# Will this change to a Trainium2 kernel pass its check?

The kernel runs 4 model parts in a row (deberta, fastc, griffin, zamba) on the 8 cores of one Trainium2 chip. It is written with Tile and Bass and kept as a source tree under src/, which a build step joins into one file. The check builds it, runs it in the instruction-level simulator with the race detector on, and compares the outputs with a reference. The source before the change passes.

## The change

~~~diff
--- a/src/common/kit.py
+++ b/src/common/kit.py
@@ -2,6 +2,7 @@
 from src.common.exchange import Window
 BF, F32 = mybir.dt.bfloat16, mybir.dt.float32
 AF, ALU = mybir.ActivationFunctionType, mybir.AluOpType
+ROOT = AF.Abs_reciprocal_sqrt
 ds = bass.ds
 class Kit:
     def __init__(self, tc, ins, outs):
--- a/src/common/norms.py
+++ b/src/common/norms.py
@@ -1,16 +1,19 @@
 from src.common import warm
 from src.common.arena import Span
-from src.common.kit import AF, ALU, F32
+from src.common.kit import AF, ALU, F32, ROOT
 CHUNK = 256
 WARM_BANK, WARM = 3, 9
 def spans(first, last):
     return [Span("ln_stats", 24 * 3, first, last, copies=2), Span("ln_mv", 8, first, last, copies=2), Span("ln_rstd", 4, first, last, copies=2)]
-def rstd_of(k, var, n, eps, scale=1.0):
+def rstd_of(k, var, n, eps, scale=1.0, on_act=True):
     nc, r = k.nc, k.sb("ln_rstd", [128, 1], F32)
-    nc.vector.tensor_scalar(out=r[:n], in0=var, scalar1=scale, scalar2=eps, op0=ALU.mult, op1=ALU.add)
-    nc.gpsimd.tensor_tensor(out=r[:n], in0=r[:n], in1=k["neghalf"][:n], op=ALU.pow)
+    if on_act:
+        nc.scalar.activation(out=r[:n], in_=var, func=ROOT, bias=k[f"eps{eps}"][:n], scale=scale)
+    else:
+        nc.vector.tensor_scalar(out=r[:n], in0=var, scalar1=scale, scalar2=eps, op0=ALU.mult, op1=ALU.add)
+        nc.gpsimd.tensor_tensor(out=r[:n], in0=r[:n], in1=k["neghalf"][:n], op=ALU.pow)
     return r[:n]
-def layer_stats(k, x, eps, parts=(), add=None, dummies=WARM, jobs=0):
+def layer_stats(k, x, eps, parts=(), add=None, dummies=WARM, jobs=0, on_act=True):
     k.idle(jobs, True)
     warm.keep(k, WARM_BANK, dummies)
     n, width = x.shape
@@ -22,7 +25,7 @@
         for at in range(lo, hi, CHUNK):
             k.nc.vector.bn_stats(out=st[:n, at // CHUNK, :], in_=x[:, at : at + CHUNK])
     k.nc.vector.bn_aggr(out=mv[:n], in_=st[:n].rearrange("p a b -> p (a b)"))
-    return mv[:n, 0:1], rstd_of(k, mv[:n, 1:2], n, eps)
+    return mv[:n, 0:1], rstd_of(k, mv[:n, 1:2], n, eps, on_act=on_act)
 def normalize(k, out, x, mean, rstd):
     k.nc.vector.tensor_scalar(out=out, in0=x, scalar1=mean, scalar2=rstd, op0=ALU.subtract, op1=ALU.mult)
 def affine(k, out, between, x, mean, rstd, gain, bias):
--- a/src/common/rms.py
+++ b/src/common/rms.py
@@ -1,6 +1,5 @@
 from src.common.arena import Span
-from src.common.kit import AF, ALU, BF, F32
-ROOT = AF.Abs_reciprocal_sqrt
+from src.common.kit import AF, ALU, BF, F32, ROOT
 def spans(prefix, n, first, last, factors=1, wide=1, sums=1):
     return [Span(f"{prefix}_sq", 2 * n * wide, first, last, copies=2), Span(f"{prefix}_ss", 4 * n, first, last, copies=sums),
             Span(f"{prefix}_rms", 4 * n // 128, first, last, copies=sums), Span(f"{prefix}_rb", 4 * n, first, last, copies=factors)]
--- a/src/deberta/mlp.py
+++ b/src/deberta/mlp.py
@@ -1,5 +1,5 @@
 from src.common import norms
-from src.common.kit import AF, F32
+from src.common.kit import AF, F32, ROOT
 from src.common.matmul import pieces
 from src.common.mlp import CHUNK, Block, feed_forward
 from src.deberta.config import D, EPS, KD, KF, NEXT, OWN
@@ -10,8 +10,7 @@
     def up(kt, c):
         return k.stream.get(f"d_up{c // 2}")[:, kt, c % 2 * CHUNK : (c % 2 + 1) * CHUNK]
     block = Block("d_up", up, [k.stream.get(f"d_up{i}") for i in range(3)], lambda m: k.stream.get(f"d_down{m // 8}")[:, m % 8, :], KD, KF, AF.Gelu_apprx_tanh, k["d_bups"], (k["d_ba"], k["d_bdown"]))
-    feed_forward(k, block, parts, hT, hid, (2, 3, 6), (4, 5), between)
-    k.table(AF.Silu)
+    feed_forward(k, block, parts, hT, hid, (2, 3, 6), (4, 5), lambda: (k.table(ROOT), between()))
     k.stream.advance("d.end")
     y, n, y0 = k.sb("d_y2", [OWN, D], F32), k.sb("d_n2", [OWN, D], F32), k.sb("y0", [OWN, D])
     meanwhile()
--- a/src/deberta/output.py
+++ b/src/deberta/output.py
@@ -1,6 +1,6 @@
 from src.common import norms
 from src.common.arena import Banks
-from src.common.kit import ALU, F32, ds
+from src.common.kit import AF, ALU, F32, ds
 from src.common.matmul import narrow, pieces
 from src.deberta.config import D, EPS, KD, OWN
 def run(k):
@@ -18,5 +18,6 @@
     hT = k.sb("d_hT", [128, KD, OWN])
     cols = k["d_cols_"]
     norms.turn_affine(k, Banks(k, [4, 5]), n[:], hT, lambda i: cols.at("ga", i), lambda i: cols.at("ba", i))
+    k.table(AF.Gelu_apprx_tanh)
     nc.vector.tensor_tensor(out=k.sb("d_x1", [OWN, D], F32)[:], in0=n[:], in1=k["d_ga"][:], op=ALU.mult)
 
--- a/src/fastc/attention.py
+++ b/src/fastc/attention.py
@@ -26,9 +26,6 @@
         nc.gpsimd.tensor_copy(out=out[(slice(None), *dst)], in_=out[(slice(None), *src)])
     k.window.post("mix", out[:].rearrange("p s t -> p (s t)"), rearrange="R (a b) (S t) -> S (R b) a t", sizes={"b": RUN})
     k.stream.advance("f.out", k["f_mixr"][0:1, 0, 0:16])
-    nc.gpsimd.tensor_copy(out=k.sb("tick", [1, 16])[:], in_=k["f_mixr"][0:1, 0, 0:16])
-    k.window.deliver(k["y0"][:])
-    k.stream.start_aside("g_yu")
     k.table(AF.Sigmoid)
     warm.keep(k, 3, 14)
 
--- a/src/fastc/conv.py
+++ b/src/fastc/conv.py
@@ -6,7 +6,9 @@
 def gated(k):
     nc, cols, w = k.nc, k["f_cols_"], k.stream.get("f_pw1")
     n, hT = k.sb("f_n", [WIN, D]), k.sb("f_hT", [128, KD, WIN])
-    mean, rstd = norms.layer_stats(k, k["f_x2"][:], EPS, dummies=11)
+    mean, rstd = norms.layer_stats(k, k["f_x2"][:], EPS, dummies=11, on_act=False)
+    k.window.deliver(k["y0"][:])
+    k.stream.start_aside("g_yu")
     norms.normalize(k, n[:], k["f_x2"][:], mean, rstd)
     norms.turn_affine(k, Banks(k, [4, 5]), n[:], hT, lambda f: cols.at("g_c", f), lambda f: cols.at("b_c", f), order=k["f_perm"][:])
     sig, uT = k.sb("f_sig", [128, KD, WIN], F32), k.sb("f_uT", [128, KD, WIN])
@@ -27,12 +29,11 @@
 def run(k):
     nc, cols = k.nc, k["f_cols_"]
     uT = gated(k)
-    k.stream.start_aside("g_ri")
     ps = k.ps(0, [128, D], F32)
     for f in range(KD):
         accumulate(nc, ps[:OWN, f * 128 : (f + 1) * 128], [(uT[:, f, j : j + OWN], k["f_diag"][:, j, f, :]) for j in range(TAPS)])
     n, sT = k.sb("f_n", [OWN, D]), k.sb("f_sT", [128, KD, OWN])
-    mean, rstd = norms.layer_stats(k, ps[:OWN], EPS)
+    mean, rstd = norms.layer_stats(k, ps[:OWN], EPS, on_act=False)
     banks = Banks(k, [4, 5])
     for lo in range(0, KD, 2):
         def silu(_, turned, lo=lo):
--- a/src/fastc/ffn.py
+++ b/src/fastc/ffn.py
@@ -4,14 +4,14 @@
 from src.common.matmul import pieces
 from src.common.mlp import CHUNK, Block, feed_forward
 from src.fastc.config import D, EPS, KD, KF, OWN
-def block(k, i, x, row, out, between, meanwhile=None, jobs=0, dummies=0):
+def block(k, i, x, row, out, between, meanwhile, jobs=0, dummies=0, on_act=True):
     nc, cols = k.nc, k["f_cols_"]
     n, hT, hid = k.sb("f_n", [OWN, D]), k.sb("f_hT", [128, KD, OWN]), k.sb(f"f_hid{i}", [128, KF, OWN])
-    mean, rstd = norms.layer_stats(k, x, EPS, dummies=dummies, jobs=jobs)
+    mean, rstd = norms.layer_stats(k, x, EPS, dummies=dummies, jobs=jobs, on_act=on_act)
     norms.normalize(k, n[:], x, mean, rstd)
     norms.turn_affine(k, Banks(k, [4, 5]), n[:], hT, lambda f: cols.at(f"g_f{i}", f), lambda f: cols.at(f"b_f{i}", f))
-    if meanwhile:
-        meanwhile()
+    k.table(AF.Silu)
+    meanwhile()
     parts = pieces(k, (0,), OWN, D)
     def up(kt, c):
         return k.stream.get(f"f_up{i}{c // 2}")[:, kt, c % 2 * CHUNK : (c % 2 + 1) * CHUNK]
@@ -21,5 +21,5 @@
 def first(k, between, meanwhile):
     block(k, 1, k["y0"][:, :D], k["f_bf1"], k.sb("f_x1", [128, D], F32)[:OWN], between, meanwhile, dummies=4)
 def second(k, between):
-    block(k, 2, k["f_x3"][:], k["f_bf2"], k.sb("f_x4", [OWN, D], F32)[:], between, jobs=4)
+    block(k, 2, k["f_x3"][:], k["f_bf2"], k.sb("f_x4", [OWN, D], F32)[:], between, lambda: k.stream.start_aside("g_ri"), jobs=4, on_act=False)
 
--- a/src/fastc/qkv.py
+++ b/src/fastc/qkv.py
@@ -1,6 +1,6 @@
 from src.common import norms, warm
 from src.common.arena import Banks
-from src.common.kit import ALU, F32, ds
+from src.common.kit import AF, ALU, F32, ds
 from src.common.matmul import accumulate
 from src.common.softmax import Job
 from src.common.stream import Bundle
@@ -51,6 +51,7 @@
     return Job(0, groups, out=[("act", lambda: k.nc.scalar.copy(out=va[:], in_=ps[:, : 6 * HD].rearrange("p (t e) -> p t e", t=6)))])
 def run(k, meanwhile):
     gather(k)
+    k.table(AF.Exp)
     edges(k)
     prepare(k)
     meanwhile()
--- a/src/griffin/inproj.py
+++ b/src/griffin/inproj.py
@@ -15,7 +15,6 @@
     norms.turn(k, Banks(k, [6]), y1[:], KB, evac)
     k.window.post("h", y1T[:].rearrange("p k t j -> p k (t j)"), repeat="R p k f -> S p k (R f)")
     nc.scalar.activation(out=sq[:], in_=y1[:], func=AF.Square, accum_out=ss[:OWN, 0:1])
-    k.idle(3, True)
     rstd = norms.rstd_of(k, ss[:OWN, 0:1], OWN, EPS, 1.0 / BLOCK)
     ps, row = k.ps(7, [128, OWN], F32), k.sb("g_row", [1, OWN], F32)
     nc.tensor.matmul(ps[:1], lhsT=rstd, rhs=k["ident32"][:OWN, :OWN], start=True, stop=True)
--- a/src/schedule.py
+++ b/src/schedule.py
@@ -1,8 +1,8 @@
 from contextlib import ExitStack
-from src.common import consts, export, mlp, rms, warm
+from src.common import consts, export, mlp, warm
 from src.common.arena import Arena, Banks
 from src.common.counts import CountSets
-from src.common.kit import AF, Kit
+from src.common.kit import AF, ROOT, Kit
 from src.common.stream import Stream
 from src.deberta import attention as d_attention
 from src.deberta import inputs as d_inputs
@@ -44,6 +44,7 @@
 def build_griffin(k):
     k["g_cols_"].build(k, 4)
     g_inputs.build(k)
+    k.table(ROOT)
 def build_zamba(k):
     k["z_cols_"].build(k, 6)
     z_inputs.build(k)
@@ -52,7 +53,7 @@
     d_qkv.first(k)
     d_attention.run(k)
     k.rank("scalar")
-    k.table(AF.Gelu_apprx_tanh)
+    k.table(ROOT)
     f_inputs.patterns(k)
     f_inputs.spread_tables(k)
     d_output.run(k)
@@ -70,24 +71,23 @@
     f_ffn.first(k, lambda: build_griffin(k), behind_norm)
     f_qkv.run(k, lambda: build_zamba(k))
     f_attention.run(k)
-    export.store(k, 0, y0)
     f_output.run(k)
     f_conv.run(k)
+    export.store(k, 0, y0)
     z_inputs.fold_weights(k)
     k.t["y1_root"] = y1 = export.rows(k, 1, 96, 512)
     g_inproj.expect(k, y1)
-    f_ffn.second(k, lambda: g_inputs.fold_weights(k))
+    f_ffn.second(k, lambda: (g_inputs.fold_weights(k), k.table(ROOT)))
     f_tail.run(k)
 def griffin(k):
     g_inproj.gather(k)
     g_inproj.prepare(k)
     z_inputs.build_rest(k)
-    k.idle(9, True)
-    warm.keep(k, 4, 3)
+    k.idle(12, True)
     g_inproj.residual(k)
+    parts = [g_inproj.project(k, half) for half in range(2)]
     k.window.deliver(k["y1"][:])
     export.store(k, 1, k["y1_root"])
-    parts = [g_inproj.project(k, half) for half in range(2)]
     k.idle(4)
     g_channels.expect(k, **z_inproj.destinations(k))
     k.table(AF.Exp)
@@ -96,7 +96,7 @@
     for send in sends[0]:
         send()
     sends.append(g_recurrent.scan(k, 1, sums[1], *parts[1]))
-    k.table(rms.ROOT)
+    k.table(ROOT)
     warm.keep(k, 3, 8)
     g_output.send_squares(k, 0, g_output.project(k, 0, 10))
     for send in sends[1]:
@@ -107,7 +107,7 @@
     squares = []
     hiddens[0].gated(lambda: squares.append(g_output.project(k, 1, 0)))
     g_output.send_squares(k, 1, squares[0])
-    k.table(rms.ROOT)
+    k.table(ROOT)
     hiddens[0].down()
     hiddens[1].norm()
 def zamba(k):
@@ -115,7 +115,7 @@
     last = k["g_hiddens"][1]
     last.product(0, 0)
     last.gated(lambda: None)
-    k.table(rms.ROOT)
+    k.table(ROOT)
     z_inproj.prepare(k)
     g_mlp.finish(k, 0)
     z_inproj.gather(k)
@@ -145,7 +145,7 @@
     z_output.project(k, 0, mixes[0][1])
     for t in range(2):
         z_output.send_squares(k, t, squares[t])
-    k.table(rms.ROOT)
+    k.table(ROOT)
     z_output.project(k, 1, mixes[1][1])
     k.window.deliver(g_mlp.rows(k, 1)[:], 1)
     export.store(k, 2, y2[1], 256)
--- a/src/zamba/inputs.py
+++ b/src/zamba/inputs.py
@@ -30,6 +30,9 @@
 def build(k):
     cols = k["z_cols_"]
     gains(k, "z_gains", 2 * KB, lambda i: cols.at("g_a", i))
+    neg = k.sb("z_negA", [HEADS, 1], F32)
+    k.nc.scalar.activation(out=neg[:], in_=cols.at("a_log"), func=AF.Exp)
+    k.nc.vector.tensor_scalar(out=neg[:], in0=neg[:], scalar1=-1.0, scalar2=None, op0=ALU.mult)
 def build_rest(k):
     nc, cols = k.nc, k["z_cols_"]
     nc.vector.tensor_copy(out=k.sb("z_skip", [128, HEADS], F32)[:], in_=k["z_skip16"][:])
@@ -37,9 +40,6 @@
     diag = k.sb("z_diag", [128, TILES, TAPS, 128])
     for i in range(TILES):
         diagonals(k, diag[:, i], 128, lambda j: cols.at(f"taps{i}", j), 0.5)
-    neg = k.sb("z_negA", [HEADS, 1], F32)
-    nc.scalar.activation(out=neg[:], in_=cols.at("a_log"), func=AF.Exp)
-    nc.vector.tensor_scalar(out=neg[:], in0=neg[:], scalar1=-1.0, scalar2=None, op0=ALU.mult)
 def fold_weights(k):
     wf = k.sb("z_wf", [128, KB, COLS])
     def part(at, n):
--- a/src/zamba/plan.py
+++ b/src/zamba/plan.py
@@ -10,7 +10,7 @@
     out = [
         s("z_h", KB * ROW, "g.proj", "z.ssd"), s("z_ss8", 2 * ROW, "g.proj", "z.proj"), s("z_x", 2 * ROW, "z.proj", "z.out"), s("z_wf", KB * COLS * 2, "f.ffn2", "z.ssd"), s("z_gains", 2 * KB * 256, "f.qkv", "g.out"),
         s("z_diag", TAPS * TILES * 256, "g.in", "z.conv"), s("z_mask", 256, "d.end", "z.ssd"), s("z_sel", HEADS * 256, "d.end", "z.ssd"), s("z_run3", ROW, "d.end", "z.ssd"), s("z_dskip", HEADS * 256, "g.in", "z.ssd"), s("z_one", 4 * TOKENS, "d.end", "z.ssd"),
-        s("z_negA", 4, "g.in", "z.ssd"), s("z_skip", 4 * HEADS, "g.in"), s("z_dtw", 2 * KB * HEADS * 2, "d.mlp", "z.in"), s("z_skip16", 2 * HEADS, "d.out", "g.in"),
+        s("z_negA", 4, "f.qkv", "z.ssd"), s("z_skip", 4 * HEADS, "g.in"), s("z_dtw", 2 * KB * HEADS * 2, "d.mlp", "z.in"), s("z_skip16", 2 * HEADS, "d.out", "g.in"),
         s("z_gz", 2 * HEADS * ROW, "z.conv", "z.ssd"), s("z_gzo", 2 * HEADS * ROW, "z.conv", "z.ssd"), s("z_t", 2 * ROW, "z.conv", copies=3), s("z_th", 2 * ROW, "z.conv", copies=3), s("z_ct", 2 * ROW, "z.proj", "z.conv", copies=3), s("z_rest", 2 * ROW, "z.proj", "z.conv"), s("z_mid", ROW, "z.proj", "z.conv"), s("z_u", TILES * (TOKENS + PAD + 1) * 2, "z.in", "z.conv"),
         s("z_uc", TILES * ROW, "z.proj", "z.ssd"), s("z_dt", 2 * ROW, "z.proj", "z.ssd", copies=4), s("z_run", 64, "z.proj", "z.ssd"),
         s("z_G", 384 * 2, "z.conv", "z.ssd"), s("z_fade", HEADS * 384 * 2, "z.conv", "z.ssd"), s("z_link", HEADS * 384 * 2, "z.conv", "z.ssd"),
~~~

## Review

The change moves window deliveries, stream side loads, activation tables and exports. How does a Window of src/common/exchange.py post, deliver, and count its semaphores?

~~~text
$ cat -n src/common/exchange.py | sed -n '1,80p'
1	from concourse import mybir
2	from concourse.libnrt import PhysicalAddress, get_dma_mask_from_physical, logical_to_physical_core_id
3	CORES = 8
4	GROUPS = [list(range(CORES))]
5	ROOT_ENGINES = 4
6	def route_to_root(arm):
7	    rank = arm.logical % CORES
8	    root = logical_to_physical_core_id(arm.logical - rank, arm.node_id_4, trn_type="TRN2")
9	    free = get_dma_mask_from_physical(arm.pa.phys, root)
10	    usable = [e for e in range(16) if free >> e & 1]
11	    first = rank * ROOT_ENGINES
12	    mask = sum(1 << usable[(first + i) % len(usable)] for i in range(ROOT_ENGINES))
13	    return rank, PhysicalAddress.from_phys(root), mask
14	class Part:
15	    def __init__(self, buf, place, src=None):
16	        self.buf, self.place, self.src = buf, place, src
17	class Window:
18	    def __init__(self, kit, dsts, roots=()):
19	        self.kit, self.dsts, self.roots = kit, dsts, roots
20	        outs = [*dsts.values()] + [root.buf for root in roots]
21	        self.block = kit.tc.collective(replica_groups=GROUPS, shared_outs=outs, sems=len(outs))
22	        self.cc = self.block.__enter__()
23	        self.sems = dict(zip([*dsts, *range(len(roots))], self.cc.sems))
24	    def post(self, name, src, **pattern):
25	        cc, dst, sem = self.cc, self.dsts[name], self.sems[name]
26	        inc = cc.remote_dma_broadcast_einops(dst, src, remote_sem=sem, **pattern)
27	        cc.wait_inc(sem, inc, acquire=[dst])
28	    def deliver(self, src, i=0):
29	        cc, root, sem = self.cc, self.roots[i], self.sems[i]
30	        for arm in self.kit.tc.SwitchCoreId([mybir.EngineType.Pool]):
31	            rank, pa, mask = route_to_root(arm)
32	            cc.remote_dma(root.place(rank), src, remote_sem=sem, pid=pa.pnc, routing_id=pa.rid, dma_engine_mask=mask)
33	            if rank == 0:
34	                cc.wait_inc(sem, CORES * ROOT_ENGINES, acquire=[root.buf])
35	    def close(self):
36	        self.block.__exit__(None, None, None)
~~~

The change also moves the side loads, which src/common/stream.py starts. Which queue does each weight load take?

~~~text
$ cat -n src/common/stream.py | sed -n '1,80p'
1	from src.common.arena import Span
2	from src.common.kit import BF
3	SEMAPHORES = 16
4	PIECE_BYTES = 2048
5	DMA_DONE = 16
6	class Load:
7	    def __init__(self, name, shape, pieces, when, until, urgent=False, whole=False, aside=False):
8	        self.aside = aside
9	        self.name, self.shape, self.when, self.until, self.urgent, self.nbytes = name, shape, when, until, urgent, 2
10	        for d in shape[1:]:
11	            self.nbytes *= d
12	        self.given = pieces if callable(pieces) else lambda: pieces
13	        self.whole = whole
14	    @property
15	    def pieces(self):
16	        return self.given() if self.whole else [p for piece in self.given() for p in split(*piece)]
17	    def span(self):
18	        return Span("w_" + self.name, self.nbytes, self.when, self.until)
19	def split(where, src):
20	    tiles = src.shape[1]
21	    step = max(1, PIECE_BYTES // (2 * src.shape[2]))
22	    first = where[1].start or 0
23	    for lo in range(0, tiles, step):
24	        hi = min(tiles, lo + step)
25	        yield (where[0], slice(first + lo, first + hi), *where[2:]), src[:, lo:hi, :]
26	class Stream:
27	    def __init__(self, kit, loads, stages):
28	        self.kit, self.tiles, self.turn = kit, {}, 0
29	        self.loads = sorted((load for load in loads if not load.aside), key=lambda load: (stages.index(load.when), not load.urgent))
30	        self.aside = {load.name: load for load in loads if load.aside}
31	        self.sems = [kit.tc.alloc_semaphore(f"ring{i}") for i in range(SEMAPHORES)]
32	    def advance(self, stage, after=None, count=99, queue=None):
33	        if after is not None:
34	            tick = self.kit.sb("tick", [1, 16], after.dtype)
35	            self.kit.nc.sync.dma_start(out=tick[:, : after.shape[-1]], in_=after)
36	        while self.loads and self.loads[0].when == stage and count:
37	            self.start(self.loads.pop(0), queue or self.kit.nc.sync)
38	            count -= 1
39	    def start_aside(self, name):
40	        self.start(self.aside[name], self.kit.nc.gpsimd, self.kit.tc.alloc_semaphore("aside_" + name))
41	    def start(self, load, queue, sem=None):
42	        k = self.kit
43	        if sem is None:
44	            sem = self.sems[self.turn % SEMAPHORES]
45	            self.turn += 1
46	        tile, pieces = k.sb("w_" + load.name, load.shape, BF), load.pieces
47	        self.tiles[load.name] = tile
48	        with k.tc.tile_critical(name="load_" + load.name, done={(sem, DMA_DONE * len(pieces)): [tile]}):
49	            for where, src in pieces:
50	                queue.dma_start(out=tile[where], in_=src).then_inc(sem, DMA_DONE)
51	    def get(self, name):
52	        return self.tiles[name]
53	class Bundle:
54	    def __init__(self, kit, name, queue=None):
55	        self.kit, self.name, self.queue, self.moves = kit, name, queue or kit.nc.sync, []
56	    def dma_start(self, *, out, in_):
57	        self.moves.append((out, in_))
58	    def start(self, *sources):
59	        tc = self.kit.tc
60	        sem = tc.alloc_semaphore(self.name)
61	        tiles = [self.kit.owner[n] for n in dict.fromkeys(out.tensor.name for out, _ in self.moves)]
62	        with tc.tile_critical(name=self.name, done={(sem, DMA_DONE * len(self.moves)): [*tiles, *sources]}):
63	            for out, in_ in self.moves:
64	                self.queue.dma_start(out=out, in_=in_).then_inc(sem, DMA_DONE)
~~~

The change moves lines in src/schedule.py. What is the order of the stages there, before the change, around the lines that the change moves?

~~~text
$ cat -n src/schedule.py | sed -n '1,80p'
1	from contextlib import ExitStack
2	from src.common import consts, export, mlp, rms, warm
3	from src.common.arena import Arena, Banks
4	from src.common.counts import CountSets
5	from src.common.kit import AF, Kit
6	from src.common.stream import Stream
7	from src.deberta import attention as d_attention
8	from src.deberta import inputs as d_inputs
9	from src.deberta import mlp as d_mlp
10	from src.deberta import output as d_output
11	from src.deberta import plan as d_plan
12	from src.deberta import qkv as d_qkv
13	from src.deberta.config import STAGES as D_STAGES
14	from src.fastc import attention as f_attention
15	from src.fastc import conv as f_conv
16	from src.fastc import ffn as f_ffn
17	from src.fastc import inputs as f_inputs
18	from src.fastc import output as f_output
19	from src.fastc import plan as f_plan
20	from src.fastc import qkv as f_qkv
21	from src.fastc import tail as f_tail
22	from src.fastc.config import STAGES as F_STAGES
23	from src.griffin import channels as g_channels
24	from src.griffin import inproj as g_inproj
25	from src.griffin import inputs as g_inputs
26	from src.griffin import mlp as g_mlp
27	from src.griffin import output as g_output
28	from src.griffin import plan as g_plan
29	from src.griffin import recurrent as g_recurrent
30	from src.griffin.config import STAGES as G_STAGES
31	from src.zamba import inproj as z_inproj
32	from src.zamba import inputs as z_inputs
33	from src.zamba import output as z_output
34	from src.zamba import plan as z_plan
35	from src.zamba import ssd as z_ssd
36	from src.zamba.config import STAGES as Z_STAGES
37	STAGES = D_STAGES + F_STAGES + G_STAGES + Z_STAGES
38	def load_inputs(k):
39	    d_inputs.load(k)
40	    f_inputs.load(k)
41	def load_later_inputs(k):
42	    g_inputs.load(k)
43	    z_inputs.load(k)
44	def build_griffin(k):
45	    k["g_cols_"].build(k, 4)
46	    g_inputs.build(k)
47	def build_zamba(k):
48	    k["z_cols_"].build(k, 6)
49	    z_inputs.build(k)
50	def deberta(k):
51	    d_inputs.turn_x(k)
52	    d_qkv.first(k)
53	    d_attention.run(k)
54	    k.rank("scalar")
55	    k.table(AF.Gelu_apprx_tanh)
56	    f_inputs.patterns(k)
57	    f_inputs.spread_tables(k)
58	    d_output.run(k)
59	    def behind_up():
60	        z_inputs.load_steps(k)
61	        f_inputs.build(k)
62	        load_later_inputs(k)
63	    return d_mlp.run(k, behind_up, lambda: f_inputs.turn(k))
64	def fastc(k, rest):
65	    y0 = export.rows(k, 0, 96, 768)
66	    f_qkv.expect(k, y0)
67	    def behind_norm():
68	        rest()
69	        z_inputs.patterns(k)
70	    f_ffn.first(k, lambda: build_griffin(k), behind_norm)
71	    f_qkv.run(k, lambda: build_zamba(k))
72	    f_attention.run(k)
73	    export.store(k, 0, y0)
74	    f_output.run(k)
75	    f_conv.run(k)
76	    z_inputs.fold_weights(k)
77	    k.t["y1_root"] = y1 = export.rows(k, 1, 96, 512)
78	    g_inproj.expect(k, y1)
79	    f_ffn.second(k, lambda: g_inputs.fold_weights(k))
80	    f_tail.run(k)
~~~

The reads showed that deliver sends on the Pool queue from the given tile to a root buffer, and that side loads go on the gpsimd queue into spans. They did not show where the tiles of the change are placed. What is the span of these tiles: y0, spare, tick, ln, g_yu, g_ri?

~~~text
$ grep -rnE 'y0|y1_?|"spare"|eps|EPS =|"tick"|neghalf|g_yu|g_ri\b|"g_ri|negA|f_mixr|STAGES =|norms\.spans|\(f"eps' src
src/griffin/config.py:9:EPS = 1e-6
src/griffin/config.py:10:STAGES = ["g.in", "g.proj", "g.gate", "g.scan", "g.out", "g.mlp", "g.down", "g.end"]
src/griffin/inproj.py:11:    nc, y1 = k.nc, k["y1"]
src/griffin/inproj.py:12:    y1T, sq, ss = k.sb("g_y1T", [128, KB // 2, OWN, 2]), k.sb("g_ysq", [OWN, BLOCK]), k.sb("ln_mv", [128, 2], F32)
src/griffin/inproj.py:14:        nc.vector.tensor_copy(out=y1T[:].rearrange("p k t j -> p k j t"), in_=ps[:].rearrange("p (k j) t -> p k j t", j=2))
src/griffin/inproj.py:15:    norms.turn(k, Banks(k, [6]), y1[:], KB, evac)
src/griffin/inproj.py:16:    k.window.post("h", y1T[:].rearrange("p k t j -> p k (t j)"), repeat="R p k f -> S p k (R f)")
src/griffin/inproj.py:17:    nc.scalar.activation(out=sq[:], in_=y1[:], func=AF.Square, accum_out=ss[:OWN, 0:1])
src/griffin/inproj.py:25:    ps, rb = k.ps(6 + half, [128, HALF], F32), k.sb("g_rin", [128, HALF], F32)
src/griffin/inputs.py:31:    for job in jobs(k, wf, lambda: k.stream.get("g_yu"), "g_gains", KB):
src/griffin/recurrent.py:7:    w, every, out = k.stream.get("g_ri"), k[f"g_u{half}"], []
src/griffin/plan.py:12:        s("g_y1T", KB * OWN * 2, "g.in"), s("g_ysq", 512 * 2, "g.in"), s("g_row", OWN * 4, "g.in"), s("g_rs", 768 * 4, "f.ffn2", "g.proj"), s("g_rin", 2 * HROW, "g.proj", copies=2), s("g_ty", 2 * HROW, "g.proj", copies=2),
src/griffin/plan.py:53:        Load("g_yu", [128, KD, 2 * CH], lambda: channels("w_y", "w_u"), "f.out", "f.ffn2", aside=True),
src/griffin/plan.py:56:        Load("g_ri", [128, KR, 2 * CH], lambda: channels("w_r", "w_i"), "f.conv", "g.gate", aside=True),
src/deberta/config.py:7:EPS = 1e-5
src/deberta/config.py:10:STAGES = ["d.in", "d.qkv", "d.attn", "d.out", "d.mlp", "d.end"]
src/deberta/output.py:8:    parts, steps = pieces(k, (0, 1), OWN, D), []
src/deberta/output.py:12:        steps += [(own[:, g, :], w[:n, 4 * i + g, :]) for g in range(4)]
src/deberta/output.py:13:    narrow(k, parts, lambda i: steps[i][0], lambda i: steps[i][1], len(steps), (k["d_bo"],), 2)
src/deberta/mlp.py:16:    y, n, y0 = k.sb("d_y2", [OWN, D], F32), k.sb("d_n2", [OWN, D], F32), k.sb("y0", [OWN, D])
src/deberta/mlp.py:20:        norms.affine(k, y0[:, lo:hi], n[:, lo:hi], y[:, lo:hi], mean, rstd, k["d_gm"][:, lo:hi], k["d_bm"][:, lo:hi])
src/deberta/plan.py:19:        Span("d_y2", D * 4, "d.end", "f.ffn1"), Span("d_n2", D * 4, "d.end", "f.ffn1"), Span("y0", D * 2, "d.end", "f.out"),
src/deberta/plan.py:23:    return out + softmax.spans("d.attn", "d.attn", Q) + norms.spans("d.out", "f.ffn1")
src/schedule.py:37:STAGES = D_STAGES + F_STAGES + G_STAGES + Z_STAGES
src/schedule.py:60:        z_inputs.load_steps(k)
src/schedule.py:65:    y0 = export.rows(k, 0, 96, 768)
src/schedule.py:66:    f_qkv.expect(k, y0)
src/schedule.py:73:    export.store(k, 0, y0)
src/schedule.py:77:    k.t["y1_root"] = y1 = export.rows(k, 1, 96, 512)
src/schedule.py:78:    g_inproj.expect(k, y1)
src/schedule.py:88:    k.window.deliver(k["y1"][:])
src/schedule.py:89:    export.store(k, 1, k["y1_root"])
src/common/kit.py:24:        self.nc.scalar.activation(out=self.sb("spare", [128, 1], F32)[:], in_=self["neghalf"][:], func=func, scale=-1.0)
src/common/stream.py:34:            tick = self.kit.sb("tick", [1, 16], after.dtype)
src/common/rms.py:21:def factors(k, prefix, bank, every, count, eps):
src/common/rms.py:26:    k.nc.scalar.activation(out=r[:], in_=ps[:], func=ROOT, bias=k[f"eps{eps}"][:], scale=1.0 / count)
src/common/rms.py:28:def inverse(k, prefix, bank, every, count, eps):
src/common/rms.py:32:    k.nc.scalar.activation(out=rb[:], in_=ps[:], func=ROOT, bias=k[f"eps{eps}"][:], scale=1.0 / count)
src/common/consts.py:4:EPS = (1e-5, 1e-6)
src/common/consts.py:6:    return [Span("ident", 256, first, last), Span("ident32", 512, first, last), Span("ones", 256, first, last), Span("neghalf", 4, first, last), Span("spare", 4, first, last), Span("ones8", 512, first, last), Span("ones32", 512, first, last), Span("tick", 64, first, last, copies=2), Span("pick", 
(70 lines in all)
~~~

The grep showed y0 spanned from d.end to f.out in src/deberta/plan.py line 19, unchanged, while deliver now stands in gated. The hazards are y0 bytes reused by f.conv tiles, late g_yu and g_ri loads, z_negA, the replaced pow, the idle jobs and the Pool order. What does src/fastc/plan.py place from f.conv on?

~~~text
$ cat -n src/fastc/plan.py | sed -n '1,80p'
1	from src.common import norms, softmax, vectors
2	from src.common.arena import Span
3	from src.common.columns import Columns, row, rows_of
4	from src.common.stream import Load
5	from src.fastc.config import D, FF, HD, HEADS, KD, KF, OWN, RUN, TAPS, TOKENS, WIN
6	GAINS = {"gout": "g_out", "bout": "b_out"}
7	ROWS = {"bf1": "b_f1down", "bo": "b_o", "bpw2": "b_pw2", "bf2": "b_f2down"}
8	def spans():
9	    s = Span
10	    out = [
11	        s("f_n", D * 2, "f.ffn1", "f.end", copies=2), s("f_hT", KD * WIN * 2, "f.ffn1", "f.end", copies=2),
12	        s("f_bup1", FF // 4 * 2, "d.in", "f.ffn1"), s("f_bup2", FF // 4 * 2, "d.in", "f.ffn2"), s("f_hid1", KF * OWN * 2, "f.ffn1"), s("f_hid2", KF * OWN * 2, "f.ffn2"),
13	        s("f_x1", D * 4, "f.ffn1", "f.out"),
14	        s("f_hall", KD * TOKENS * 2, "f.ffn1", "f.attn"),
15	        s("f_cs", 6 * 32 * 2, "d.in", "d.out", copies=2), s("f_cs4", 6 * 128 * 2, "d.out", "d.end", copies=2), s("f_C", TOKENS * 2, "d.end", "f.qkv"), s("f_S", TOKENS * 2, "d.end", "f.qkv"),
16	        s("f_sign", 8, "d.out", "d.end"), s("f_mask", 40, "d.out", "f.conv"), s("f_side", 8, "d.out", "f.conv"),
17	        s("f_perm", WIN * 2, "d.out", "f.conv"), s("f_diag", TAPS * KD * 256, "d.mlp", "f.conv"),
18	        s("f_rot", 384 * 4, "f.qkv", copies=4), s("f_qT", TOKENS, "f.qkv", "f.attn", copies=2), s("f_kT", TOKENS * 2, "f.qkv", "f.attn"),
19	        s("f_va", 6 * HD * 2, "f.qkv", "f.attn"), s("f_mix", 8 * WIN * 2, "f.attn", "f.out"), s("f_mixr", HD // RUN * WIN * 2, "f.ffn1", "f.out"),
20	        s("f_x2", D * 4, "f.out", "f.ffn2"), s("f_sig", KD * WIN * 4, "f.conv"), s("f_uT", KD * WIN * 2, "f.conv"),
21	        s("f_sT", KD * OWN * 2, "f.conv"), s("f_cv", D * 4, "f.conv"), s("f_x3", D * 4, "f.conv", "f.end"),
22	        s("f_x4", D * 4, "f.end"), s("f_n5", D * 4, "f.end"), s("y1", D * 2, "f.end", "g.end"),
23	    ]
24	    out += vectors.spans("f", {n: D for n in GAINS} | {"rows1": len(ROWS) * D}, "d.in", "f.end")
25	    out += Columns.spans("f_cols", 87, "d.in", "d.end", "f.end")
26	    return out + softmax.spans("f.attn", "f.attn", 384) + norms.spans("f.ffn1", "f.end")
27	def columns(ins):
28	    def v(name):
29	        return ins["fastc_" + name]
30	    def swap(x):
31	        return x[32:64], x[0:32]
32	    entries = [(n, rows_of(v(n))) for n in ("g_f1", "b_f1", "g_a", "b_a", "g_c", "b_c", "b_pw1", "g_dw", "b_dw", "g_f2", "b_f2")]
33	    entries.append(("taps", [(0, v("taps").rearrange("j (f w) -> (j f) w", w=128))]))
34	    entries += [("bv", row(v("b_v"))), ("bqk", row(v("b_q"), v("b_k"))), ("bsw", row(*swap(v("b_q")), *swap(v("b_k"))))]
35	    return Columns("f_cols", entries)
36	def loads(ins):
37	    every = slice(None)
38	    def tiles(name):
39	        return ins["fastc_" + name].rearrange("(k p) n -> p k n", p=128)
40	    def whole(name, shape, src, when, until):
41	        return Load(name, shape, [((every,) * len(shape), src)], when, until)
42	    def ffn(i, when_up, when_down, until):
43	        up, down = tiles(f"w_f{i}up"), tiles(f"w_f{i}down")
44	        out = [whole(f"f_up{i}{c}", [128, KD, 1024], up[:, :, c * 1024 : (c + 1) * 1024], when_up, until) for c in range(FF // 1024)]
45	        return out + [whole(f"f_dn{i}{c}", [128, 8, D], down[:, c * 8 : (c + 1) * 8, :], when_down, until) for c in range(KF // 8)]
46	    wq, wk, wv = tiles("w_q"), tiles("w_k"), tiles("w_v")
47	    parts = [wq, wk, wq[:, :, 32:64], wq[:, :, 0:32], wk[:, :, 32:64], wk[:, :, 0:32], wv]
48	    pieces, c = [], 0
49	    for ap in parts:
50	        pieces.append(((every, every, slice(c, c + ap.shape[2])), ap))
51	        c += ap.shape[2]
52	    wo = ins["fastc_w_o"].rearrange("(h a b) n -> h b a n", h=HEADS, b=RUN)
53	    wo = [((slice(h * RUN, (h + 1) * RUN), every, every), wo[h]) for h in range(HEADS)]
54	    mid = [
55	        Load("f_qkv", [128, KD, c], pieces, "d.mlp", "f.attn"), Load("f_wo", [128, HD // RUN, D], wo, "d.mlp", "f.out", whole=True),
56	        whole("f_pw1", [128, KD, 1024], tiles("w_pw1"), "d.mlp", "f.conv"), whole("f_pw2", [128, KD, D], tiles("w_pw2"), "d.mlp", "f.conv"),
57	    ]
58	    return ffn(1, "d.out", "d.out", "f.ffn1") + mid + ffn(2, "d.end", "f.qkv", "f.ffn2")
~~~

The change moves deliver behind layer_stats in src/fastc/conv.py. Which tiles does gated take before that point, and what follows in the function?

~~~text
$ cat -n src/fastc/conv.py | sed -n '1,60p'
1	from src.common import norms
2	from src.common.arena import Banks
3	from src.common.kit import AF, ALU, F32
4	from src.common.matmul import accumulate, narrow, pieces, wide
5	from src.fastc.config import D, EDGE, EPS, KD, OWN, TAPS, WIN
6	def gated(k):
7	    nc, cols, w = k.nc, k["f_cols_"], k.stream.get("f_pw1")
8	    n, hT = k.sb("f_n", [WIN, D]), k.sb("f_hT", [128, KD, WIN])
9	    mean, rstd = norms.layer_stats(k, k["f_x2"][:], EPS, dummies=11)
10	    norms.normalize(k, n[:], k["f_x2"][:], mean, rstd)
11	    norms.turn_affine(k, Banks(k, [4, 5]), n[:], hT, lambda f: cols.at("g_c", f), lambda f: cols.at("b_c", f), order=k["f_perm"][:])
12	    sig, uT = k.sb("f_sig", [128, KD, WIN], F32), k.sb("f_uT", [128, KD, WIN])
13	    def evac(m, ps):
14	        f = m % KD
15	        if m < KD:
16	            nc.scalar.activation(out=sig[:, f, :], in_=ps, func=AF.Sigmoid, bias=cols.at("b_pw1", KD + f), scale=1.0)
17	            for i, part in enumerate((slice(0, EDGE), slice(WIN - EDGE, WIN))):
18	                if m == KD - 1:
19	                    nc.vector.tensor_scalar(out=sig[:, :, part], in0=sig[:, :, part], scalar1=k["f_side"][:, i : i + 1], scalar2=None, op0=ALU.mult)
20	        else:
21	            nc.vector.scalar_tensor_tensor(out=uT[:, f, :], in0=ps, scalar=cols.at("b_pw1", f), in1=sig[:, f, :], op0=ALU.add, op1=ALU.mult)
22	    def weight(kt, m):
23	        at = ((m + KD) % (2 * KD)) * 128
24	        return w[:, kt, at : at + 128]
25	    wide(k, Banks(k, [2, 3, 6, 7]), 2 * KD, WIN, weight, lambda kt: hT[:, kt, :], KD, evac)
26	    return uT
27	def run(k):
28	    nc, cols = k.nc, k["f_cols_"]
29	    uT = gated(k)
30	    k.stream.start_aside("g_ri")
31	    ps = k.ps(0, [128, D], F32)
32	    for f in range(KD):
33	        accumulate(nc, ps[:OWN, f * 128 : (f + 1) * 128], [(uT[:, f, j : j + OWN], k["f_diag"][:, j, f, :]) for j in range(TAPS)])
34	    n, sT = k.sb("f_n", [OWN, D]), k.sb("f_sT", [128, KD, OWN])
35	    mean, rstd = norms.layer_stats(k, ps[:OWN], EPS)
36	    banks = Banks(k, [4, 5])
37	    for lo in range(0, KD, 2):
38	        def silu(_, turned, lo=lo):
39	            for i in range(2):
40	                f = lo + i
41	                nc.scalar.activation(out=sT[:, f, :], in_=turned[:, i, :], func=AF.Silu, bias=cols.at("b_dw", f), scale=cols.at("g_dw", f))
42	        part = slice(lo * 128, (lo + 2) * 128)
43	        norms.normalize(k, n[:, part], ps[:OWN, part], mean, rstd)
44	        norms.turn(k, banks, n[:, part], 2, silu)
45	    w = k.stream.get("f_pw2")
46	    parts = pieces(k, (1,), OWN, D)
47	    narrow(k, parts, lambda f: sT[:, f, :], lambda f: w[:, f, :], KD, (k["f_bpw2"],))
48	    nc.vector.tensor_tensor(out=k.sb("f_x3", [OWN, D], F32)[:], in0=parts[0][1], in1=k["f_x2"][:OWN], op=ALU.add)
~~~

The schedule runs f_output between f_attention and f_conv. Which tiles does src/fastc/output.py take, and does it advance the stream to f.conv before deliver?

~~~text
$ cat -n src/fastc/output.py | sed -n '1,60p'
1	from src.common.kit import ALU, F32
2	from src.common.matmul import narrow, pieces
3	from src.fastc.config import D, WIN
4	def run(k):
5	    parts, w, got = pieces(k, (0,), WIN, D), k.stream.get("f_wo"), k["f_mixr"]
6	    narrow(k, parts, lambda a: got[:, a, :], lambda a: w[:, a, :], got.shape[1], (k["f_bo"],))
7	    x2 = k.sb("f_x2", [WIN, D], F32)
8	    k.nc.vector.tensor_tensor(out=x2[:], in0=parts[0][1], in1=k["f_x1"][:WIN], op=ALU.add)
~~~

The lines show that gated takes f_n and f_hT (live from f.ffn1) before deliver, while f_sig and f_uT come after it, so y0 is safe unless a job or queue intrudes. When do the eps constants exist, which the new activation reads?

~~~text
$ cat -n src/common/consts.py | sed -n '1,50p'
1	from src.common import warm
2	from src.common.arena import Span
3	from src.common.kit import ALU, BF, F32
4	EPS = (1e-5, 1e-6)
5	def spans(first, last):
6	    return [Span("ident", 256, first, last), Span("ident32", 512, first, last), Span("ones", 256, first, last), Span("neghalf", 4, first, last), Span("spare", 4, first, last), Span("ones8", 512, first, last), Span("ones32", 512, first, last), Span("tick", 64, first, last, copies=2), Span("pick", 4 * 104 * 2, first, last)] + [Span(f"eps{e}", 4, first, last) for e in EPS]
7	def diagonal(nc, tile, base=0):
8	    nc.gpsimd.memset(tile, 1.0)
9	    nc.gpsimd.affine_select(out=tile, in_=tile, pattern=[[-1, tile.shape[-1]]], compare_op=ALU.is_equal, fill=0.0, base=base, channel_multiplier=1)
10	def build(k):
11	    nc = k.nc
12	    diagonal(nc, k.sb("ident", [128, 128], BF)[:])
13	    warm.build(k)
14	    diagonal(nc, k.sb("ident32", [128, 128], F32)[:])
15	    nc.gpsimd.memset(k.sb("ones", [128, 128], BF)[:], 1.0)
16	    pick = k.sb("pick", [128, 4, 104], BF)
17	    nc.gpsimd.memset(pick[:], 1.0)
18	    nc.gpsimd.affine_select(out=pick[:], in_=pick[:], pattern=[[-32, 4], [0, 104]], compare_op=ALU.is_equal, fill=0.0, base=0, channel_multiplier=1)
19	    nc.gpsimd.memset(k.sb("neghalf", [128, 1], F32)[:], -0.5)
20	    for name, n in (("ones8", 8), ("ones32", 128)):
21	        nc.gpsimd.memset(k.sb(name, [n, 128], F32)[:], 1.0)
22	    for e in EPS:
23	        nc.gpsimd.memset(k.sb(f"eps{e}", [128, 1], F32)[:], e)
~~~

The read of src/common/consts.py showed both eps tiles built by gpsimd memset at lines 22 and 23 with spans over all stages given. src/common/exchange.py calls tc.collective, remote_dma and wait_inc from the library. Where does the library define these, which tell when a source tile is released?

~~~text
$ grep -rnE 'def (collective|wait_inc|remote_dma\b|remote_dma\(|remote_dma_broadcast_einops|SwitchCoreId|tile_critical|tile_release)|class .*(Collective|Switch)' lib/concourse
(library or docs, not printed)
~~~

The grep pointed to lib/concourse/tile.py line 603 for TileCollectiveContext. What does remote_dma, from line 1108, do with its source tile and its local completion?

~~~text
$ cat -n lib/concourse/tile.py | sed -n '1108,1187p'
(library or docs, not printed)
~~~

lib/concourse/tile.py showed that Tile gives a remote_dma that names no local_sem a completion semaphore that releases its source. The earlier list was cut at 40 lines. Which lines read z_negA, and which spans cover z_cols and the tiles that begin at f.ffn2, in the zamba tree?

~~~text
$ grep -rnE 'z_negA|a_log|z_cols|norms\.|f\.ffn2|f\.end|g\.in"|EPS\b' src/zamba
src/zamba/config.py:9:EPS = 1e-5
src/zamba/config.py:13:SPEC |= {f"zamba_{v}": (ALL,) for v in ("dt_bias", "a_log", "skip", "g_o")}
src/zamba/output.py:5:from src.zamba.config import D, EPS, HEADS, INNER, TOKENS
src/zamba/output.py:26:    rstd = rms.factors(k, "zo", 7, k["z_sss"][t], INNER, EPS)
src/zamba/inproj.py:6:from src.zamba.config import BLOCK, CH, EPS, HEADS, KB, PAD, STATE, TILES, TOKENS
src/zamba/inproj.py:25:    rb = rms.inverse(k, "z", 6, k["z_ss8"], BLOCK, EPS)
src/zamba/inproj.py:57:        gain = k["z_cols_"].at("g_o", h)
src/zamba/inproj.py:77:    k.nc.scalar.activation(out=dt[:], in_=da[:], func=AF.Softplus, bias=k["z_cols_"].at("dt_bias"), scale=1.0)
src/zamba/inproj.py:81:    k.nc.vector.tensor_scalar(out=da[:], in0=dt[:], scalar1=k["z_negA"][:], scalar2=None, op0=ALU.mult)
src/zamba/inputs.py:10:    k.t["z_cols_"] = cols = columns(k, "scalar")
src/zamba/inputs.py:31:    cols = k["z_cols_"]
src/zamba/inputs.py:34:    nc, cols = k.nc, k["z_cols_"]
src/zamba/inputs.py:40:    neg = k.sb("z_negA", [HEADS, 1], F32)
src/zamba/inputs.py:41:    nc.scalar.activation(out=neg[:], in_=cols.at("a_log"), func=AF.Exp)
src/zamba/plan.py:11:        s("z_h", KB * ROW, "g.proj", "z.ssd"), s("z_ss8", 2 * ROW, "g.proj", "z.proj"), s("z_x", 2 * ROW, "z.proj", "z.out"), s("z_wf", KB * COLS * 2, "f.ffn2", "z.ssd"), s("z_gains", 2 * KB * 256, "f.qkv", "g.out"),
src/zamba/plan.py:12:        s("z_diag", TAPS * TILES * 256, "g.in", "z.conv"), s("z_mask", 256, "d.end", "z.ssd"), s("z_sel", HEADS * 256, "d.end", "z.ssd"), s("z_run3", ROW, "d.end", "z.ssd"), s("z_dskip", HEADS * 256, "g.in", "z.ssd"), s("z_one", 4 * TOKENS, "d.end", "z.ssd"),
src/zamba/plan.py:13:        s("z_negA", 4, "g.in", "z.ssd"), s("z_skip", 4 * HEADS, "g.in"), s("z_dtw", 2 * KB * HEADS * 2, "d.mlp", "z.in"), s("z_skip16", 2 * HEADS, "d.out", "g.in"),
src/zamba/plan.py:20:    out += Columns.spans("z_cols", 16 + TAPS * TILES + HEADS + 2, "d.out", "f.qkv", "z.end")
src/zamba/plan.py:28:    return Columns("z_cols", entries + [("g_o", rows_of(v("g_o"))), ("dt_bias", row(v("dt_bias"))), ("a_log", row(v("a_log")))])
src/zamba/plan.py:36:        Load("z_v", [128, 2 * KB, CH], [((every,) * 3, u[:, :, ds(k.rank("sync") * CH, CH)])], "f.qkv", "g.in"),
src/zamba/plan.py:38:        Load("z_pg", [128, 2 * KB, 2 * STATE], pg, "f.qkv", "g.in"),
src/zamba/ssd.py:14:    k.t["z_cols3"] = cols
src/zamba/ssd.py:33:    banks, vd, cols = k["z_banks"], k.sb("z_vd", [128, 2, HEADS, HD]), k["z_cols3"]
src/zamba/ssd.py:47:    out, cols = k.sb("z_fade", [128, 3, HEADS, 128]), k["z_cols3"]
~~~

The zamba grep showed z_negA read at src/zamba/inproj.py line 81. The grep of spans showed only some lines of src/griffin/plan.py. Which tiles there begin at or after f.conv, and do the ln tiles live in g.in?

~~~text
$ cat -n src/griffin/plan.py | sed -n '5,58p'
5	from src.common.stream import Load
6	from src.griffin.config import CH, D, HALF, HID, KB, KD, KR, MAIN, MH, OWN, PAD, PART, TAPS, TOKENS
7	ROW = TOKENS * 2
8	HROW = HALF * 2
9	def spans():
10	    s = Span
11	    out = [
12	        s("g_y1T", KB * OWN * 2, "g.in"), s("g_ysq", 512 * 2, "g.in"), s("g_row", OWN * 4, "g.in"), s("g_rs", 768 * 4, "f.ffn2", "g.proj"), s("g_rin", 2 * HROW, "g.proj", copies=2), s("g_ty", 2 * HROW, "g.proj", copies=2),
13	        s("g_h", KB * 768 * 2, "f.ffn2", "g.proj"), s("g_x", ROW, "g.proj", "g.mlp"), s("g_cb", 8, "f.ffn1", "g.proj"), s("g_bt", 4, "f.ffn1"),
14	        s("g_wf", KB * 2 * CH * 2, "f.ffn2", "g.proj"), s("g_gains", 2 * KB * 256, "f.ffn1", "f.ffn2"), s("g_diag", TAPS * 256, "f.ffn1", "g.proj"), s("g_diag_e", TAPS * 64, "f.ffn1", "g.proj"),
15	        s("g_hc", 8, "f.ffn1", "g.scan"), s("g_hb", 16, "f.ffn1", "g.scan"),
16	        s("g_side", HROW, "g.proj", "g.scan", copies=4), s("g_u", (TOKENS + PAD) * 2, "g.in", "g.proj", copies=2), s("g_uc", HROW, "g.proj", "g.scan", copies=4),
17	        s("g_uall", KR * HROW, "f.ffn2", "g.gate", copies=2), s("g_ts", HROW, "g.scan", "g.mlp", copies=4), s("g_tall", KR * HROW, "g.proj", "g.mlp", copies=2),
18	        s("g_x1", 2 * ROW, "g.out", "z.out"), s("g_x1g", HROW, "g.out", "g.mlp", copies=2), s("g_hall", KD * HROW, "g.proj", "g.end", copies=2),
19	        s("g_ss8", 2 * HROW, "g.proj", "g.end", copies=2), s("g_got", KD * HROW, "g.proj", "z.ssd", copies=2),
20	        s("g_t", 2 * HROW, "g.mlp", "g.end", copies=2), s("g_gl", 2 * HROW, "g.mlp", "g.end", copies=2),
21	        s("g_hid", MH * HROW, "g.mlp", "z.in", copies=2), s("g_part", KD * HROW, "g.down", "z.in", copies=2), s("g_y", 2 * HROW, "g.end", "z.ssd", copies=2), s("y2T", ROW, "g.end", "z.out"), s("g_rows", HROW, "z.proj", "z.out", copies=2),
22	    ]
23	    out += [s("g_" + n, 2 * HROW, "g.gate", "g.scan", copies=2) for n in ("thr", "thi", "keep", "q", "iu")] + [s("g_trail", 2 * HROW, "g.gate", "g.scan", copies=4)]
24	    out += Columns.spans("g_cols", 26, "d.out", "f.ffn1", "g.end")
25	    return out + rms.spans("g", HALF, "g.out", "z.ssd", 2)
26	def runs(k, engine):
27	    r = k.rank(engine)
28	    return (r * MAIN, MAIN), (r * PART + 8 * MAIN, PART), (r * PART + 9 * MAIN, PART)
29	def columns(k, engine):
30	    main, *extra = runs(k, engine)
31	    def v(name, run=None):
32	        ap = k.ins["griffin_" + name]
33	        return ap if run is None else ap[ds(*run)]
34	    def taps(run):
35	        return v("taps")[:, ds(*run)]
36	    entries = [("g_a", rows_of(v("g_a"))), ("taps", [(0, taps(main))]), ("taps_e", [(i * PART, taps(e)) for i, e in enumerate(extra)])]
37	    entries += [(n, row(v(n, main))) for n in ("b_y", "b_u", "b_r", "b_i", "rate")] + [(n, row(v(n))) for n in ("b_o", "g_m")]
38	    entries += [(n + m + "_e", row(*(v("b_" + x, e) for x in (n, m) for e in extra))) for n, m in ("yu", "ri")]
39	    return Columns("g_cols", entries + [("rate_e", row(*(v("rate", e) for e in extra)))])
40	def loads(k):
41	    every = slice(None)
42	    def tiles(name):
43	        return k.ins["griffin_" + name].rearrange("(k p) n -> p k n", p=128)
44	    def whole(name, shape, src, when, until):
45	        return Load(name, shape, [((every,) * 3, src)], when, until)
46	    def channels(first, second):
47	        (main, *extra), out, at = runs(k, "gpsimd"), [], 0
48	        for name, run in ((first, main), (second, main), *((n, e) for n in (first, second) for e in extra)):
49	            out.append(((every, every, slice(at, at + run[1])), tiles(name)[:, :, ds(*run)]))
50	            at += run[1]
51	        return out
52	    return [
53	        Load("g_yu", [128, KD, 2 * CH], lambda: channels("w_y", "w_u"), "f.out", "f.ffn2", aside=True),
54	        whole("g_gate", [128, KD, HID], tiles("w_mgate"), "f.out", "g.end"), whole("g_up", [128, KD, HID], tiles("w_mup"), "f.out", "g.end"),
55	        whole("g_down", [128, MH, D], tiles("w_mdown"), "f.out", "z.in"), whole("g_wo", [128, KR, 128], tiles("w_o"), "f.out", "g.mlp"),
56	        Load("g_ri", [128, KR, 2 * CH], lambda: channels("w_r", "w_i"), "f.conv", "g.gate", aside=True),
57	    ]
~~~

griffin/plan.py shows no ln span for g.in. The exact placement once z_negA lives longer was not shown, and that hazard stays open.

## Verdict

1. The change moves 1/sqrt to ACT for most norms, delivers y0 and loads g_yu in gated, loads g_ri in ffn2, projects before delivering y1, builds z_negA at f.qkv.
2. y0: its span still ends at f.out (deberta/plan.py 19), the send now stands in f.conv. gated takes f_n and f_hT first, live from f.ffn1 (fastc/plan.py 11); f_sig and f_uT come after. g_ri, from f.conv, comes later. The send names no local_sem, so Tile assigns it the semaphore that releases y0 (tile.py 1121-1122).
3. The lost tick: pow stays on Pool in gated (on_act=False) and depends on f_x2, hence f_mixr. Stores follow their deliver.
4. g_yu and g_ri start later but inside their spans, before the g_wf fold and the griffin stage.
5. eps tiles: built in consts.py 22-23 for 1e-5 and 1e-6, the same form as rms.py 26.
6. z_negA: z_cols is built just before, its span covers f.qkv, and the plan line was widened.
7. Jobs: 3+9 became 12, still before residual.
8. Open: the new layout (ln tiles lie outside their spans in g.in already). It weighs little; the kernel likely passes.

Forecast: passes.

## The check

~~~text
tile_stack_deberta_fastc_griffin_zamba.py: 50 modules, 2043 lines
Relative error of output 0 in the simulator: 3.491e-03
Relative error of output 1 in the simulator: 4.760e-03
Relative error of output 2 in the simulator: 7.048e-03
Relative error of output 3 in the simulator: 8.094e-03
1 passed
~~~

## What the pass rests on

The check passed with errors below 1e-2 in all four outputs, so the hazards left open did not fire. This patch puts the store of y0 back in its old place, ahead of the deliver that now stands in gated. Does the safety of the change rest on that order?

In src/common/exchange.py line 34 the wait_inc on the root's semaphore, in the arm of rank 0, acquires root_out0, and that core's later accesses to root_out0 wait for the arrivals from all cores. The change moved deliver into gated and therefore moved export.store(k, 0, y0) behind f_conv.run. With the store back before f_output.run, it is traced ahead of deliver and its wait_inc, so nothing orders the sync queue's read of root_out0 behind the peers' writes. Core 0 should then read root_out0 before it is written.

~~~diff
--- a/src/schedule.py
+++ b/src/schedule.py
@@ -71,9 +71,9 @@
     f_ffn.first(k, lambda: build_griffin(k), behind_norm)
     f_qkv.run(k, lambda: build_zamba(k))
     f_attention.run(k)
+    export.store(k, 0, y0)
     f_output.run(k)
     f_conv.run(k)
-    export.store(k, 0, y0)
     z_inputs.fold_weights(k)
     k.t["y1_root"] = y1 = export.rows(k, 1, 96, 512)
     g_inproj.expect(k, y1)
~~~

The kernel should build and the run should fail on worker 1, likely with an uninitialized read of root_out0 by the sync DMA of the store; a RaceCondition on root_out0 is the less likely message.

~~~text
tile_stack_deberta_fastc_griffin_zamba.py: 50 modules, 2043 lines
E   concourse.bass_interp.WorkerRaceCondition: Worker process crashed during simulation: 1 (exit code 1)
E   Worker 1 raised bass_rust.RaceCondition: Multi-core race on root_out0: prior op issued by core 0, current op issued by core 0 (detected on core 0)
E   READ(root_out0) without proper synchronization with prior op WRITE(root_out0) that updates collective_6_88 to 4, but this READ only waited on collective_6_88 >= 0. The current op is SDMA packets on HWDGE queue of SP (qSPDynamicHW) engines 0,1,2,3,4,5,6,7,8,9,10,11,12,13,14,15 (#193 on engine 0).
E   Prior Instruction I-2007 :  PL RemoteDMAHostgenTriggerAnt wait:S[monotonic_255]>=R[Pool_monotonic_255_cnt] out=[dt.bfloat16@root_out0_set:[[1, 1], [1, 73728]]] in=[dt.bfloat16@y0_0_1304_set:[[768, 96], [1, 768]]] local_sem_update=SyncUpdate(sync_type='semaphore', id=161, ant_name='DMAHOSTGEN0_88', update_mode='sem-add-imm', update_value=4, update_reg=None) dma_engine_masks=[15] alu_ops=[0] n_srcs=[1] n_dsts=[1] dst_core_ids=[4] dst_routing_ids=[0] dst_write_sems=[142] dst_write_sem_names=['collective_6_88'] src_core_ids=[256] src_read_sems=[256] src_read_sem_names=['']  layer=timed_kernel
E   Current Instruction I-1971 :  SP DMACopy out=[dt.bfloat16@out_0_set:R[SP_tmp_12076][[18432, 32], [1, 18432]], R64[SP_bcreg1_lo:SP_bcreg1_hi]] in=[dt.bfloat16@root_out0_set:[[18432, 32], [1, 18432]], R64[SP_bcreg1_lo:SP_bcreg1_hi]] queue=qSPDynamicHW mode=Copy oob_is_err=False cce_op=AluOpType.bypass single_packet=False ant_dge_precooked=False  update:S[DMAHW1_88]+=16 layer=timed_kernel
E   Prior WRITE AP: PhysicalAccessPattern(ap=[[1, 1], [1, 73728]], offset=0, dtype=dt.bfloat16, dynamic_ap_info=None, memref='root_out0', memsetref='root_out0_set', shape_register=None, bass_ap=None)
E   Current READ AP: PhysicalAccessPattern(ap=[[18432, 32], [1, 18432]], offset=0, dtype=dt.bfloat16, dynamic_ap_info=None, memref='root_out0', memsetref='root_out0_set', shape_register=None, bass_ap=None)
E   Shadow view of prior WRITE:1341
E   Shadow view of current READ:1521
E   Prior Instruction Traceback:
E     File "test_sim_stack_deberta_fastc_griffin_zamba.py", line 1161, in test_tile_stack_deberta_fastc_griffin_zamba
E       _rtest()
E     File "test_sim_stack_deberta_fastc_griffin_zamba.py", line 867, in test_tile_stack_deberta_fastc_griffin_zamba
E       _ret = tile_stack_deberta_fastc_griffin_zamba_kernel(tc, ins, outs)
E     File "src/main.py:9, in tile_stack_deberta_fastc_griffin_zamba_kernel
E       schedule__run(tc, ins, outs)
E     File "src/schedule.py:167, in schedule__run
E       schedule__fastc(k, schedule__deberta(k))
E     File "src/schedule.py:76, in schedule__fastc
E       fastc_conv__run(k)
E     File "src/fastc/conv.py:31, in fastc_conv__run
E       uT = fastc_conv__gated(k)
E     File "src/fastc/conv.py:10, in fastc_conv__gated
E       k.window.deliver(k["y0"][:])
E     File "src/common/exchange.py:32, in deliver
E       cc.remote_dma(root.place(rank), src, remote_sem=sem, pid=pa.pnc, routing_id=pa.rid, dma_engine_mask=mask)
E     File "concourse/tile.py", line 1128, in remote_dma
E   Current Instruction Traceback:
E     File "test_sim_stack_deberta_fastc_griffin_zamba.py", line 1161, in test_tile_stack_deberta_fastc_griffin_zamba
E       _rtest()
E     File "test_sim_stack_deberta_fastc_griffin_zamba.py", line 867, in test_tile_stack_deberta_fastc_griffin_zamba
E       _ret = tile_stack_deberta_fastc_griffin_zamba_kernel(tc, ins, outs)
E     File "src/main.py:9, in tile_stack_deberta_fastc_griffin_zamba_kernel
E       schedule__run(tc, ins, outs)
E     File "src/schedule.py:167, in schedule__run
E       schedule__fastc(k, schedule__deberta(k))
E     File "src/schedule.py:74, in schedule__fastc
E       common_export__store(k, 0, y0)
E     File "src/common/export.py:15, in common_export__store
E       k.nc.sync.dma_start(out=k.outs[index][first : first + n, :], in_=part.buf, cond=k.rank("sync") < 1)
E   caused by RuntimeError: in instruction I-1971: OpDebugInfo(OpDebugInfoData { op_name: None, tensorizer_id: None, filename: Some("tile_stack_deberta_fastc_griffin_zamba.py"), lineno: Some(339), bass_funcname: Some("common_export__store"), kernel_name: Some("test_tile_stack_deberta_fastc_griffin_zamba:timed_kernel"), 
1 failed
~~~

## Why

In the passing version src/schedule.py calls export.store(k, 0, y0) after f_conv.run, whose gated calls deliver for y0, so the store's read of root_out0 is traced after the wait_inc in src/common/exchange.py that acquires this buffer. Moving only that store back ahead of f_output.run gave a RaceCondition on root_out0: the sync queue's read had waited only on collective_6_88 >= 0. The runs do not isolate the y0 span, the eps tiles, z_negA, the later g_ri load or the moved jobs.

The forecast had core 0 read root_out0 before it was written; the race detector instead named core 0's own remote write as the prior operation.

With the store of y0 traced after its deliver, the source before the change and the changed version both passed; with it traced ahead, root_out0 raced.

Read before the verdict: src/common/exchange.py:1-80, src/common/stream.py:1-80, src/schedule.py:1-80, src/fastc/plan.py:1-80, src/fastc/conv.py:1-60, src/fastc/output.py:1-60, src/common/consts.py:1-50, lib/concourse/tile.py:1108-1187, src/griffin/plan.py:5-58.
